# Will this change to a Trainium2 kernel pass its check?

The kernel runs 3 model parts in a row (internlm, longf, tinymoe) on the 8 cores of one Trainium2 chip. It is written with Tile and Bass and kept as a source tree under src/, which a build step joins into one file. The check builds it, runs it in the instruction-level simulator with the race detector on, and compares the outputs with a reference. The source before the change passes.

## The change

~~~diff
--- a/src/common/program.py
+++ b/src/common/program.py
@@ -12,10 +12,10 @@
         self.stream = Stream(tc, self.marks)
         self.flips = Banks(self.arena, [0, 1])
         self.pairs = Banks(self.arena, [2, 3])
-        self.wide = Banks(self.arena, [2, 3, 4, 5], width=2)
+        self.wide = Banks(self.arena, [4, 5, 6, 7], width=2)
         self.turns = Banks(self.arena, [5, 4])
         self.mixes = Banks(self.arena, [5])
-        self.heads = Banks(self.arena, [6])
+        self.heads = Banks(self.arena, [6, 7])
         self.outputs = Banks(self.arena, [7])
         self.near = Banks(self.arena, [2, 3], width=2)
         self.scores = Banks(self.arena, [4, 5])
--- a/src/internlm/attention.py
+++ b/src/internlm/attention.py
@@ -2,7 +2,7 @@
 from src.common.pe import chain, flip
 from src.common.softmax import softmax
 from src.common.types import BF16, F32, P
-from src.internlm.config import HEAD, QUERIES, SCALE
+from src.internlm.config import HEAD, QUERIES, SCALE, TILES
 BANK_TILES = 4
 def score(k, plan, i, g):
     ring = k.pairs if i < BANK_TILES else k.wide
@@ -21,7 +21,7 @@
 def flip_weights(k, plan, i):
     count = i + 1
     turned = plan.weightsT.take()
-    for g, engine in enumerate(("dve", "act")):
+    for g, engine in enumerate(("act" if count == TILES else "dve", "act")):
         bank = k.turns.take("turn", [P, count, P], BF16)
         flip(k.nc, bank, [plan.weighted[i][g][:, j, :] for j in range(count)], k.consts.ident)
         copy(k.nc, engine, turned[:, :count, g, :], bank[:])
--- a/src/internlm/config.py
+++ b/src/internlm/config.py
@@ -10,6 +10,7 @@
 QKV = (QUERIES + 2) * HEAD
 WEIGHTS = (("w_q", QUERIES * HEAD), ("w_k", HEAD), ("w_v", HEAD))
 CHUNKS = 2
+ANGLE_PARTS = (range(1), range(1, TILES))
 COLUMNS = 256
 READERS = 3
 
--- a/src/internlm/loads.py
+++ b/src/internlm/loads.py
@@ -1,22 +1,26 @@
 from src.common.stream import Load
 from src.common.types import P
-from src.internlm.config import CHUNKS, QUERIES, STEPS, TILES, WEIGHTS
+from src.internlm.config import ANGLE_PARTS, CHUNKS, QUERIES, STEPS, TILES, WEIGHTS
 def projection_loads(k, plan, c):
     size = STEPS // CHUNKS
     for (name, _), tile in zip(WEIGHTS, plan.w[c]):
         src = k.ins[f"internlm_{name}"][:, :].rearrange("(p s) n -> p s n", s=STEPS)
         yield Load(tile, tile[:], src[:, c * size : (c + 1) * size, :])
+def angle_loads(k, plan, part):
+    rows = slice(ANGLE_PARTS[part][0] * P, (ANGLE_PARTS[part][-1] + 1) * P)
+    for name, tile in zip(("cos", "sin"), plan.angles[part]):
+        yield Load(tile, tile[:], k.ins[f"internlm_{name}"][rows, :].rearrange("(i p) e -> p i e", p=P))
 def first_loads(k, plan):
-    queues = ("scalar", "scalar", "sync", "sync", "sync")
-    x = [Load(plan.x[i], plan.x[i][:], k.ins["internlm_x"][i * P : (i + 1) * P, :], queues[i]) for i in range(TILES)]
+    x = [Load(plan.x[i], plan.x[i][:], k.ins["internlm_x"][i * P : (i + 1) * P, :], "sync" if i else "scalar") for i in range(TILES)]
     yield x[0]
     yield Load(plan.gain, plan.gain[:], k.ins["internlm_g_a"][:].rearrange("(p s) -> p s", s=STEPS), "scalar")
     yield from projection_loads(k, plan, 0)
     yield x[1]
+    yield from angle_loads(k, plan, 0)
     yield from projection_loads(k, plan, 1)
-    yield from x[2:]
-    for name, tile in (("cos", plan.cos), ("sin", plan.sin)):
-        yield Load(tile, tile[:], k.ins[f"internlm_{name}"][:, :].rearrange("(i p) e -> p i e", p=P), "gpsimd")
+    yield x[2]
+    yield from angle_loads(k, plan, 1)
+    yield from x[3:]
 def output_loads(k, plan):
     src = k.ins["internlm_w_o"][:, :].rearrange("(r g p) n -> p r g n", g=QUERIES, p=P)
     yield Load(plan.w_o, plan.w_o[:], src, "gpsimd")
--- a/src/internlm/plan.py
+++ b/src/internlm/plan.py
@@ -1,7 +1,7 @@
-from src.common.arena import A, C, D, Ring
+from src.common.arena import A, B, C, D, Ring
 from src.common.memory import GATHERED, WORK, WORK_END, X_OWN, Y_ALL
 from src.common.types import BF16, CORES, F32, P
-from src.internlm.config import CHUNKS, COLUMNS, HEAD, QUERIES, STEPS, TILES, TURNED, WEIGHTS, WIDTH
+from src.internlm.config import ANGLE_PARTS, CHUNKS, COLUMNS, HEAD, QUERIES, STEPS, TILES, TURNED, WEIGHTS, WIDTH
 ORDER = (1, 2, 3, 4, 0)
 class Plan:
     def __init__(self, k):
@@ -17,15 +17,16 @@
         self.xT = Ring(a, "xT", [P, STEPS, P], BF16, D, 2, "attn1")
         self.mix_all = [a.sbuf("mix_all", [P, CORES, QUERIES, P], BF16, GATHERED + 4096 * i, "load-proj1") for i in tiles]
         self.w_o = a.sbuf("w_o", [P, CORES, QUERIES, COLUMNS], BF16, D + 28_672, "load-proj1")
-        self.y = Ring(a, "y", [P, COLUMNS], BF16, D, 3, "proj1-attn2")
+        self.y = Ring(a, "y", [P, COLUMNS], BF16, B + 24_576, 3, "proj1-attn2")
         self.x_own = a.sbuf("x_own", [P, TILES, COLUMNS], BF16, X_OWN, "load-proj1")
         self.y_all = [a.sbuf("y_all", [P, CORES, COLUMNS], BF16, Y_ALL + 4096 * ORDER.index(i), "load-attn2") for i in tiles]
         self.junk = Ring(a, "junk", [P, WIDTH], BF16, A + 24_576, 1, "load")
         self.gain_wide = a.sbuf("gain_wide", [P, STEPS], F32, A + 28_672, "load")
         s = k.area(WORK, WORK_END)
         self.gain = s.take("gain", [P, STEPS], BF16, "load-attn1")
-        self.cos = s.take("cos", [P, TILES, HEAD // 2], BF16, "load-attn1")
-        self.sin = s.take("sin", [P, TILES, HEAD // 2], BF16, "load-attn1")
+        self.angles = [
+            [s.take(name, [P, len(part), HEAD // 2], BF16, "load-attn1") for name in ("cos", "sin")] for part in ANGLE_PARTS
+        ]
         self.root = s.take("root", [P, TILES], F32, "load-attn1")
         self.mean_square = s.take("mean_square", [P, TILES], F32, "load-attn1")
         self.raw = s.ring("raw", [P, TURNED, HEAD], BF16, 1, "attn1")
@@ -38,4 +39,7 @@
         self.small = s.ring("small", [P, 4, QUERIES], F32, 4, "attn1")
         self.mix = s.ring("mix", [P, QUERIES, P], BF16, 3, "attn1")
         self.flipped, self.projected, self.heads, self.weighted, self.landed = {}, {}, {}, {}, {}
+    def angles_of(self, i):
+        part = next(n for n, tiles in enumerate(ANGLE_PARTS) if i in tiles)
+        return [t[:, i - ANGLE_PARTS[part][0], :] for t in self.angles[part]]
 
--- a/src/internlm/qkv.py
+++ b/src/internlm/qkv.py
@@ -23,8 +23,9 @@
     scaled(nc, "act", raw[:].rearrange("t h e -> t (h e)"), qkv[:, 0 : TURNED * HEAD], root)
     scaled(nc, "act", plan.v[:, i, :], qkv[:, TURNED * HEAD :], root)
     pairs, straight, crossed, out = (t.rearrange("t h (two e) -> t h two e", two=2) for t in (raw[:], part[:, 0], part[:, 1], qk[:]))
-    cos = plan.cos[:, i, :].unsqueeze(1).unsqueeze(1).to_broadcast([P, TURNED, 2, HEAD // 2])
-    sin = plan.sin[:, i, :].unsqueeze(1).to_broadcast([P, TURNED, HEAD // 2])
+    cos, sin = plan.angles_of(i)
+    cos = cos.unsqueeze(1).unsqueeze(1).to_broadcast([P, TURNED, 2, HEAD // 2])
+    sin = sin.unsqueeze(1).to_broadcast([P, TURNED, HEAD // 2])
     nc.vector.tensor_tensor(straight, pairs, cos, ALU.mult)
     for half in range(2):
         nc.vector.tensor_tensor(crossed[:, :, half, :], pairs[:, :, 1 - half, :], sin, ALU.mult)
--- a/src/longf/near.py
+++ b/src/longf/near.py
@@ -34,6 +34,7 @@
     layer_norm(k.nc, out, z, gain, bias, EPS, plan.scratch.take(), plan.near_wide[:], k.consts.half[:], begun)
 def end_projection(k, plan):
     wide_chain(k, plan.near_out, [(plan.near_mix_all[:, r, :], plan.w_o[:, r, :]) for r in range(WORKERS)], False, True)
+def norm_mid(k, plan):
     norm(k, plan, plan.near_mid[:], plan.near_out[:, 0:WIDTH], "a")
 def flip_mid(k, plan):
     bank = k.flips.take("flip", [P, STEPS, NEAR], BF16)
--- a/src/schedule.py
+++ b/src/schedule.py
@@ -73,6 +73,7 @@
         near_steps = (
             lambda: near.begin_projection(k, p, self.one),
             lambda: near.end_projection(k, p),
+            lambda: near.norm_mid(k, p),
             lambda: near.flip_mid(k, p),
             lambda: near.lift(k, p),
             lambda: near.begin_lower(k, p),
--- a/src/score.py
+++ b/src/score.py
@@ -49,33 +49,28 @@
 load_lower = step("load_lower")
 INTERNLM = (
     stats(0), flip(0), stats(1), fold(0), fold(1), load_w_o(), load_biases(), load_rows(), load_lift(0),
-    project(0, 0), project(0, 1), flip(1), project(0, 2), project(0, 3), stats(2),
-    load_heads(), project(1, 0), project(1, 1), flip_heads(0), project(1, 2), flip(2), weigh(0), project(1, 3),
-    stats(3),
-    project(2, 0), flip_weights(0), project(2, 1), flip_heads(1), mix(0), project(2, 2), flip(3), weigh(1),
-    project(2, 3), stats(4), late_consts(),
-    project(3, 0), flip_weights(1), project(3, 1), flip_heads(2), mix(1), project(3, 2), flip(4), weigh(2),
-    project(3, 3),
-    project(4, 0), flip_weights(2), project(4, 1), flip_heads(3), mix(2), project(4, 2), weigh(3), project(4, 3),
-    warm(3), flip_weights(3),
-    flip_heads(4), mix(3), output(1), output(2), weigh(4), output(3),
+    project(0, 0), project(0, 1), flip(1), project(0, 2), project(0, 3), stats(2), load_heads(),
+    project(1, 0), project(1, 1), flip(2), project(1, 2), flip_heads(0), weigh(0), project(1, 3), stats(3),
+    project(2, 0), project(2, 1), flip_heads(1), flip_weights(0), flip(3), weigh(1), mix(0), project(2, 2), project(2, 3),
+    late_consts(),
+    project(3, 0), flip_heads(2), flip_weights(1), project(3, 1), mix(1), weigh(2), flip(4), project(3, 2), project(3, 3),
+    flip_weights(2), flip_heads(3), mix(2), weigh(3), output(1), project(4, 0), project(4, 1), flip_weights(3), mix(3),
+    stats(4), output(2), project(4, 2), output(3), project(4, 3),
 )
 CROSSING = (
-    links(0), flip2(0), project2(0), flip_heads2(0), flip2(1), project2(1), flip_heads2(1), near_consts(),
+    links(0), flip2(0), flip2(1), project2(0), project2(1), flip_heads2(0), flip_heads2(1), flip_heads(4), near_consts(),
 )
 LONGF = (
-    flip2(2), store(1, 2, 3), project2(2), flip_heads2(2), near_attend(0), near(0), flip_weights(4), near_attend(1),
-    near_attend(2), mix(4), output(0), spread_norm(0), spread_norm(1), weigh2(0),
-    near(1), mark(2), load_lift(1, after=2), warm(2),
-    near(2), near(3), near(4), near(5), output(4), weigh2(1), near(6), load_step_biases(), load_small(),
-    spread_norm(2), spread_norm(3), flip_weights2(0), mix2(0), load_own(), near(7), links(1), load_lift(2, after=3),
-    load_lower(0, after=3), store(4, 0), load_lower(1, after=3), warm(2),
+    flip2(2), store(1, 2, 3), project2(2), flip_heads2(2), near_attend(0), near(0), near_attend(1), near_attend(2),
+    spread_norm(0), spread_norm(1), weigh(4), near(1), mark(2), load_lift(1, after=2), flip_weights(4), near(2), mix(4),
+    output(0), near(3), near(4), near(5), near(6), weigh2(0), output(4), load_step_biases(), load_small(),
+    near(7), links(1), spread_norm(2), spread_norm(3), weigh2(1), flip_weights2(0), mix2(0), flip2(3), project2(3), load_own(),
+    near(8), load_lift(2, after=3), load_lower(0, after=3), store(4, 0), load_lower(1, after=3), warm(2),
 )
 TINYMOE = (
-    tokens3(0), tokens3(1), flip2(3), lift(0, 0), flip_weights2(1), project2(3), lift(0, 1), mix2(1), tokens3(2),
-    flip_heads2(3), lift(0, 2), weigh2(2), lift(0, 3), gate(0), load_lift(3), flip_weights2(2), weigh2(3), lift(1, 0),
-    mix2(2), lift(1, 1), lift(1, 2), flip_weights2(3), lift(1, 3), gate(1), mix2(3), load_lower(2), load_lift(4),
-    own(0),
+    tokens3(0), tokens3(1), flip_heads2(3), lift(0, 0), weigh2(2), flip_weights2(1), lift(0, 1), mix2(1), tokens3(2),
+    lift(0, 2), weigh2(3), lift(0, 3), gate(0), load_lift(3), flip_weights2(2), lift(1, 0), mix2(2), lift(1, 1),
+    flip_weights2(3), lift(1, 2), mix2(3), own(0), lift(1, 3), gate(1), load_lower(2), load_lift(4),
     lower(0), load_lower(3), expert(2), load_lower(4), own(1), expert(3), own(2), expert(4),
     own_lift(0), own_lift(1), own_lift(2), own_lower(0), own_lower(1), own_lower(2), own_lower(3), own_lower(4),
     own_lower(5), own(3), lower(4), finish(0), own(4), finish(1), finish(2),
--- a/src/tinymoe/plan.py
+++ b/src/tinymoe/plan.py
@@ -5,7 +5,7 @@
 MATRIX = 12_288
 PLACES = (
     (A, "attn1-moe", A + 2 * MATRIX, "attn1-moe"),
-    (B, "load-moe", B + 2 * MATRIX, "load-moe"),
+    (B, "load-moe", B + 2 * MATRIX, "crit2-moe"),
     (C + MATRIX, "ffn2-moe", C, "moe"),
     (A, "moe2", A + 2 * MATRIX, "moe2"),
     (B, "moe2", B + 2 * MATRIX, "moe2"),
~~~

## Review

The diff moves PSUM banks, rings and stage ranges in several files. How does src/common/arena.py place tiles, banks and rings, and how does it treat stage ranges that overlap?

~~~text
$ cat -n src/common/arena.py | sed -n '1,64p'
1	from math import prod
2	from src.common.types import BYTES
3	SLOT = 36_864
4	A, B, C, D = (n * SLOT for n in range(4))
5	SMALL = 4 * SLOT
6	END = 212_800
7	BANK = 2048
8	PHASES = ("load", "attn1", "proj1", "attn2", "crit2", "ffn2", "moe", "moe2", "out")
9	def size_of(shape, dtype):
10	    return -(-prod(shape[1:]) * BYTES[dtype] // 32) * 32
11	class Arena:
12	    def __init__(self, tc, stack):
13	        self.pool = stack.enter_context(tc.sbuf_pool(name="arena", bufs=1))
14	        self.banks = stack.enter_context(tc.psum_pool(name="banks", bufs=1))
15	        self.spots = []
16	        self.count = 0
17	    def fresh(self, name):
18	        self.count += 1
19	        return f"{name}_{self.count}"
20	    def claim(self, name, at, size, life):
21	        first, last = (PHASES.index(x) for x in (life.split("-") * 2)[:2])
22	        assert at % 32 == 0 and at + size <= END, (name, at, size)
23	        for other, lo, hi, since, until in self.spots:
24	            clash = at < hi and lo < at + size and first <= until and since <= last
25	            assert not clash, f"{name} and {other} share bytes"
26	        self.spots.append((name, at, at + size, first, last))
27	    def put(self, name, shape, dtype, at):
28	        label = self.fresh(name)
29	        return self.pool.tile(list(shape), dtype, name=label, tag=label, offset=at)
30	    def sbuf(self, name, shape, dtype, at, life):
31	        self.claim(name, at, size_of(shape, dtype), life)
32	        return self.put(name, shape, dtype, at)
33	    def psum(self, name, shape, dtype, bank):
34	        assert bank + -(-prod(shape[1:]) * BYTES[dtype] // BANK) <= 8, name
35	        label = self.fresh(name)
36	        return self.banks.tile(list(shape), dtype, name=label, tag=label, offset=bank * BANK)
37	class Area:
38	    def __init__(self, arena, start, end):
39	        self.arena, self.at, self.end = arena, start, end
40	    def _room(self, name, shape, dtype, count=1):
41	        at = self.at
42	        self.at += size_of(shape, dtype) * count
43	        assert self.at <= self.end, f"{name} ends at {self.at}, past {self.end}"
44	        return at
45	    def take(self, name, shape, dtype, life):
46	        return self.arena.sbuf(name, shape, dtype, self._room(name, shape, dtype), life)
47	    def ring(self, name, shape, dtype, count, life):
48	        return Ring(self.arena, name, shape, dtype, self._room(name, shape, dtype, count), count, life)
49	class Banks:
50	    def __init__(self, arena, banks, width=1):
51	        self.arena, self.places, self.turn = arena, banks[::width], 0
52	    def take(self, name, shape, dtype):
53	        bank = self.places[self.turn % len(self.places)]
54	        self.turn += 1
55	        return self.arena.psum(name, shape, dtype, bank)
56	class Ring:
57	    def __init__(self, arena, name, shape, dtype, at, count, life):
58	        self.arena, self.name, self.shape, self.dtype, self.at, self.count, self.turn = arena, name, list(shape), dtype, at, count, 0
59	        self.size = size_of(shape, dtype)
60	        arena.claim(name, at, self.size * count, life)
61	    def take(self):
62	        at = self.at + self.size * (self.turn % self.count)
63	        self.turn += 1
64	        return self.arena.put(self.name, self.shape, self.dtype, at)
~~~

arena.py showed that claim refuses tiles whose declared bytes and phases both overlap, as well as an offset off the multiples of 32 or an end past END, that put places each taken tile at an explicit offset, and that Banks steps through banks[::width] without a claim. How does schedule.py turn each score step into instructions?

~~~text
$ cat -n src/schedule.py | sed -n '1,80p'
1	from contextlib import ExitStack
2	from src import score
3	from src.common.exchange import exchange
4	from src.common.pe import keep_warm
5	from src.common.program import Program
6	from src.common.types import F32, P
7	from src.internlm import attention as attention1
8	from src.internlm import loads as loads1
9	from src.internlm import output as output1
10	from src.internlm import qkv as qkv1
11	from src.internlm import tokens as tokens1
12	from src.internlm.config import STEPS as STEPS1
13	from src.internlm.config import TILES as TILES1
14	from src.internlm.plan import Plan as Plan1
15	from src.longf import attention as attention2
16	from src.longf import loads as loads2
17	from src.longf import near, own
18	from src.longf import qkv as qkv2
19	from src.longf import tokens as tokens2
20	from src.longf.plan import Plan as Plan2
21	from src.tinymoe import experts as experts3
22	from src.tinymoe import loads as loads3
23	from src.tinymoe import output as output3
24	from src.tinymoe import tokens as tokens3
25	from src.tinymoe.pipeline import Pipeline
26	from src.tinymoe.plan import Plan as Plan3
27	QUARTER = STEPS1 // 4
28	LATER_SENDS = 14
29	class Schedule:
30	    def __init__(self, k):
31	        self.k, self.core, self.pool_core = k, k.nc.sync.partition_id(), k.nc.gpsimd.partition_id()
32	        self.one, self.two, self.three = Plan1(k), Plan2(k), Plan3(k)
33	        self.links = ExitStack()
34	        self.link = self.mark = None
35	        self.steps = self.internlm() | self.longf() | self.tinymoe()
36	    def connect(self, outs, sends, stream=None, spare=0):
37	        self.links.close()
38	        self.link = self.links.enter_context(exchange(self.k.tc, outs, sends, stream, spare))
39	    def play(self, steps):
40	        for step in steps:
41	            self.mark = step.after
42	            self.steps[step.name](*step.numbers)
43	    def load(self, loads):
44	        self.k.stream.load(loads, self.mark)
45	    def begin(self):
46	        self.load(loads1.first_loads(self.k, self.one))
47	        self.connect([t[:] for t in self.one.mix_all[:-1] + self.one.y_all[1:-1]], 3 * TILES1 - 5, spare=LATER_SENDS)
48	    def internlm(self):
49	        k, p = self.k, self.one
50	        return {
51	            "load_w_o": lambda: self.load(loads1.output_loads(k, p)),
52	            "stats": lambda i: tokens1.statistics(k, p, i, self.pool_core),
53	            "flip": lambda i: tokens1.flip_tokens(k, p, i),
54	            "fold": lambda c: tokens1.fold_gain(k, p, c),
55	            "project": lambda i, q: qkv1.project(k, p, i, range(q * QUARTER, (q + 1) * QUARTER)),
56	            "flip_heads": lambda i: qkv1.flip_heads(k, p, i),
57	            "weigh": lambda i: attention1.weigh(k, p, i),
58	            "flip_weights": lambda i: attention1.flip_weights(k, p, i),
59	            "mix": lambda i: attention1.mix_values(k, self.link, p, i),
60	            "output": lambda i: output1.project_out(k, self.link, p, i),
61	            "store": lambda *tiles: output1.store_output(k, self.link, p, tiles),
62	        }
63	    def longf(self):
64	        k, p = self.k, self.two
65	        def near_links():
66	            last = (self.one.mix_all[-1], self.one.y_all[-1], self.one.y_all[0])
67	            self.connect([t[:] for t in (p.near_mix_all, p.near_parts, p.near_sum, *last)], 8, "near")
68	        def last_links():
69	            arrivals = (p.mix_all, p.midT_all, p.parts, self.three.parts, self.three.y_all)
70	            self.connect([t[:] for t in arrivals], 6, "last")
71	        group = attention2.near_group()
72	        tile = attention2.tile_group
73	        near_steps = (
74	            lambda: near.begin_projection(k, p, self.one),
75	            lambda: near.end_projection(k, p),
76	            lambda: near.flip_mid(k, p),
77	            lambda: near.lift(k, p),
78	            lambda: near.begin_lower(k, p),
79	            lambda: near.lower(k, self.link, p),
80	            lambda: near.sum_parts(k, self.link, p),
~~~

schedule.py lines 39 to 44 play steps in score order and pass each step's after mark to the stream, and lines 47 to 70 open exchanges of fixed send counts. Does common/exchange.py name fixed semaphore counts that the new order of sends could disturb?

~~~text
$ cat -n src/common/exchange.py | sed -n '1,31p'
1	from contextlib import contextmanager
2	from src.common import first
3	from src.common.types import CHIP
4	class Exchange:
5	    def __init__(self, tc, handle, spare):
6	        self.tc, self.handle, self.used, self.sent = tc, handle, spare, []
7	    def _send(self, out, src, **pattern):
8	        sem = self.handle.sems[self.used]
9	        self.used += 1
10	        got = self.handle.remote_dma_broadcast_einops(out, src, remote_sem=sem, **pattern)
11	        self.handle.wait_inc(sem, got, acquire=[out])
12	    def to_first(self, whole, landing, src):
13	        sem = self.handle.sems[self.used]
14	        self.used += 1
15	        self.sent.append((sem, first.send(self.tc, self.handle, sem, landing, src), whole))
16	    def collect(self, store):
17	        first.collect(self.tc, self.handle, self.sent, store)
18	    def gather_from(self, senders, out, src, pattern, landing):
19	        sems = self.handle.sems[self.used : self.used + 2]
20	        self.used += 2
21	        got, gained = first.gather_from(self.tc, self.handle, senders, sems, out, src, pattern, landing)
22	        self.handle.wait_inc(sems[0], got, acquire=[out[:, :senders]])
23	        return sems[1], gained, out[:, senders:]
24	    def gather(self, out, src, pattern, **sizes):
25	        self._send(out, src, repeat=pattern, sizes=sizes)
26	    def scatter(self, out, src, pattern, **sizes):
27	        self._send(out, src, rearrange=pattern, sizes=sizes)
28	@contextmanager
29	def exchange(tc, outs, sends, stream=None, spare=0):
30	    with tc.collective(replica_groups=CHIP, shared_outs=outs, sems=sends + spare, stream=stream) as handle:
31	        yield Exchange(tc, handle, spare)
~~~

What slots and lives does tinymoe/plan.py give the matrices, of which the change shortens the one at B plus twice MATRIX?

~~~text
$ cat -n src/tinymoe/plan.py | sed -n '1,42p'
1	from src.common.arena import A, B, C, D
2	from src.common.memory import GATHERED, WORK, WORK_END, Y_ALL
3	from src.common.types import BF16, CORES, F32, P
4	from src.tinymoe.config import COLUMNS, EXPERTS, HIDDEN, HIDDEN_STEPS, SOURCE_WIDTH, STEPS, TOKENS, WIDTH
5	MATRIX = 12_288
6	PLACES = (
7	    (A, "attn1-moe", A + 2 * MATRIX, "attn1-moe"),
8	    (B, "load-moe", B + 2 * MATRIX, "load-moe"),
9	    (C + MATRIX, "ffn2-moe", C, "moe"),
10	    (A, "moe2", A + 2 * MATRIX, "moe2"),
11	    (B, "moe2", B + 2 * MATRIX, "moe2"),
12	)
13	class Plan:
14	    def __init__(self, k):
15	        a = k.arena
16	        self.gate, self.up, self.down = [], [], []
17	        for lift, lift_life, lower, lower_life in PLACES:
18	            self.gate.append(a.sbuf("gate", [P, STEPS, HIDDEN], BF16, lift, lift_life))
19	            self.up.append(a.sbuf("up", [P, STEPS, HIDDEN], BF16, lift + MATRIX, lift_life))
20	            self.down.append(a.sbuf("down", [P, HIDDEN_STEPS, WIDTH], BF16, lower, lower_life))
21	        s = k.area(Y_ALL, Y_ALL + 12_288)
22	        self.hT = s.take("hT", [P, STEPS, TOKENS], BF16, "moe-moe2")
23	        self.root = s.take("root3", [P, TOKENS], F32, "moe-moe2")
24	        self.factor = s.take("factor", [P, EXPERTS, TOKENS], F32, "moe-moe2")
25	        self.gated = s.ring("gated", [P, HIDDEN_STEPS, TOKENS], F32, 2, "moe-moe2")
26	        self.lifted = s.ring("lifted", [P, HIDDEN_STEPS, TOKENS], F32, 2, "moe-moe2")
27	        self.hidden = s.ring("hidden3", [P, HIDDEN_STEPS, TOKENS], BF16, 2, "moe-moe2")
28	        s = k.area(WORK + 13_824, WORK_END - 1760)
29	        self.mean_square = s.take("mean_square3", [TOKENS, 1], F32, "moe")
30	        self.scale = s.take("scale3", [TOKENS, 1], F32, "moe")
31	        self.high = s.take("high", [TOKENS, 1], BF16, "moe")
32	        self.low = s.take("low", [TOKENS, 1], F32, "moe")
33	        self.scales = s.take("scales", [TOKENS, 2, TOKENS], BF16, "moe")
34	        self.junk = a.sbuf("junk3", [TOKENS, SOURCE_WIDTH], BF16, D, "moe")
35	        s = k.area(Y_ALL - 256, Y_ALL)
36	        self.gain = s.take("gain3", [P, STEPS // 2, 2], BF16, "attn2-moe2")
37	        self.gates = s.take("gates", [TOKENS, EXPERTS], BF16, "attn2-moe2")
38	        s = k.area(GATHERED, GATHERED + 10_240)
39	        self.parts = s.take("parts3", [TOKENS, CORES, COLUMNS], F32, "ffn2-out")
40	        self.y_all = s.take("y3_all", [TOKENS, CORES, COLUMNS], BF16, "ffn2-out")
41	        self.total = s.take("total3", [TOKENS, COLUMNS], BF16, "ffn2-out")
42	        self.part = a.sbuf("part3", [TOKENS, WIDTH], F32, C, "moe2-out")
~~~

The diff inserts one entry in the near_steps tuple. How do the near steps of src/longf/near.py use near_out, the wide chain and marks, given that end_projection is split into two steps?

~~~text
$ cat -n src/longf/near.py | sed -n '1,64p'
1	from src.common.consts import MASKED, keep
2	from src.common.evac import copy
3	from src.common.norms import add_parts, layer_norm
4	from src.common.pe import chain, cut, flip
5	from src.common.types import ALU, BF16, F32, FN, P
6	from src.longf.config import EPS, HIDDEN_STEPS, NEAR, NEAR_PARTS, NORMS, ROW_DOWN, ROW_NORMS, ROW_O, ROWS, STEPS, WIDTH, WINDOW, WORKERS
7	from src.longf.tokens import rows_of
8	ARRIVED = 3
9	COLUMNS = (slice(0, NEAR_PARTS[0]), slice(NEAR_PARTS[0], WIDTH))
10	BANKS = [NEAR, 2 * NEAR_PARTS[0]]
11	def constants(k, plan):
12	    nc = k.nc
13	    for n, pick in enumerate(plan.picks):
14	        nc.gpsimd.memset(pick[:], 1.0)
15	        keep(nc, pick[:], -2, ALU.is_equal, n * P - 1, 1, 0.0)
16	    nc.gpsimd.memset(plan.near_mask[:], 0.0)
17	    keep(nc, plan.near_mask[:], 1, ALU.is_ge, WINDOW - 1, -2, MASKED)
18	    keep(nc, plan.near_mask[:], -1, ALU.is_ge, WINDOW + 1, 2, MASKED)
19	def wide_chain(k, out, pairs, start, stop, banks=COLUMNS):
20	    for columns in banks:
21	        chain(k.nc, out[:, columns], [(lhsT, rhs[:, columns]) for lhsT, rhs in pairs], start=start, stop=stop)
22	def begin_projection(k, plan, before):
23	    out = plan.near_out = k.near.take("near_out", BANKS, F32)
24	    bias = (k.consts.row(ROW_O, ROWS, NEAR), plan.rows[:])
25	    wide_chain(k, out, [bias, *((pick[:], rows_of(before, n)) for n, pick in enumerate(plan.picks))], True, False)
26	def spread_norm(k, plan, n):
27	    for columns, engine in zip(COLUMNS, ("act", "dve")):
28	        out = k.sums.take("spread", [P, columns.stop - columns.start], F32)
29	        chain(k.nc, out[:], [(k.consts.row(ROW_NORMS + n, ROWS, P), plan.rows[:, columns])])
30	        copy(k.nc, engine, plan.norms[:, n, columns], out[:])
31	def norm(k, plan, out, z, which, mark=None):
32	    gain, bias = (plan.norms[:NEAR, NORMS.index(f"{x}_{which}"), :] for x in "gb")
33	    begun = mark and (lambda: k.marks.pass_by(k.nc.vector, mark))
34	    layer_norm(k.nc, out, z, gain, bias, EPS, plan.scratch.take(), plan.near_wide[:], k.consts.half[:], begun)
35	def end_projection(k, plan):
36	    wide_chain(k, plan.near_out, [(plan.near_mix_all[:, r, :], plan.w_o[:, r, :]) for r in range(WORKERS)], False, True)
37	    norm(k, plan, plan.near_mid[:], plan.near_out[:, 0:WIDTH], "a")
38	def flip_mid(k, plan):
39	    bank = k.flips.take("flip", [P, STEPS, NEAR], BF16)
40	    flip(k.nc, bank, cut(plan.near_mid[:]), k.consts.ident)
41	    copy(k.nc, "dve", plan.near_midT[:], bank[:])
42	def lift(k, plan):
43	    bank = k.sums.take("near_hidden", [P, HIDDEN_STEPS, NEAR], F32)
44	    ones = k.consts.ident[0:HIDDEN_STEPS, 0:HIDDEN_STEPS].unsqueeze(2).to_broadcast([HIDDEN_STEPS, HIDDEN_STEPS, NEAR])
45	    k.nc.tensor.matmul(bank[:], lhsT=plan.b_up[:], rhs=ones, start=True, stop=False)
46	    for f in range(HIDDEN_STEPS):
47	        pairs = [(plan.w_up[:, s, f * P : (f + 1) * P], plan.near_midT[:, s, :]) for s in range(STEPS)]
48	        chain(k.nc, bank[:, f, :], pairs, start=False, stop=f == HIDDEN_STEPS - 1)
49	    k.nc.scalar.activation(plan.near_hidden[:], bank[:], FN.Gelu_apprx_tanh)
50	def begin_lower(k, plan):
51	    out = plan.near_down = k.near.take("near_down", BANKS, F32)
52	    bias = (k.consts.row(ROW_DOWN, ROWS, NEAR, k.consts.eighth), plan.rows[:])
53	    wide_chain(k, out, [bias, (k.consts.eighth[:NEAR, :NEAR], plan.near_mid[:])], True, False)
54	def lower(k, link, plan):
55	    pairs = [(plan.near_hidden[:, f, :], plan.w_down[:, f, :]) for f in range(HIDDEN_STEPS)]
56	    for columns, engine in zip(COLUMNS, ("act", "dve")):
57	        wide_chain(k, plan.near_down, pairs, False, True, [columns])
58	        copy(k.nc, engine, plan.near_part[:, columns], plan.near_down[:, columns])
59	    link.scatter(plan.near_parts[:], plan.near_part[:], "R t (S c) -> S t R c")
60	def sum_parts(k, link, plan):
61	    add_parts(k.nc, plan.near_total[:], plan.near_parts[:])
62	    link.gather(plan.near_sum[:], plan.near_total[:], "R t c -> S t R c")
63	def finish(k, plan):
64	    norm(k, plan, plan.near_y[:], plan.near_sum[:].rearrange("t r c -> t (r c)"), "m", ARRIVED)
~~~

The diff moves the wide Banks to 4 to 7 and heads to 6 and 7. Which banks do score, weigh, flip_weights and mix_values of src/internlm/attention.py take?

~~~text
$ cat -n src/internlm/attention.py | sed -n '1,34p'
1	from src.common.evac import copy
2	from src.common.pe import chain, flip
3	from src.common.softmax import softmax
4	from src.common.types import BF16, F32, P
5	from src.internlm.config import HEAD, QUERIES, SCALE
6	BANK_TILES = 4
7	def score(k, plan, i, g):
8	    ring = k.pairs if i < BANK_TILES else k.wide
9	    out = ring.take("score", [P, i + 1, P], F32)
10	    query, keys = plan.qkT[:, i, g, :], plan.qkT[:, :, QUERIES, :]
11	    for first in range(0, i + 1, BANK_TILES):
12	        last = min(first + BANK_TILES, i + 1)
13	        k.nc.tensor.matmul(out[:, first:last, :], lhsT=query, rhs=keys[:, first:last, :], start=True, stop=last <= i)
14	    chain(k.nc, out[:, i, :], [(k.consts.ident[:], k.consts.upto[:])], start=False)
15	    return out
16	def weigh(k, plan, i):
17	    scores = [score(k, plan, i, g)[:].rearrange("t j r -> t (j r)") for g in range(QUERIES)]
18	    tiles = plan.weighted[i] = [plan.weights.take() for _ in range(QUERIES)]
19	    flat = [t[:].rearrange("t j r -> t (j r)")[:, : (i + 1) * P] for t in tiles]
20	    softmax(k.nc, flat, scores, SCALE, plan.small.take()[:])
21	def flip_weights(k, plan, i):
22	    count = i + 1
23	    turned = plan.weightsT.take()
24	    for g, engine in enumerate(("dve", "act")):
25	        bank = k.turns.take("turn", [P, count, P], BF16)
26	        flip(k.nc, bank, [plan.weighted[i][g][:, j, :] for j in range(count)], k.consts.ident)
27	        copy(k.nc, engine, turned[:, :count, g, :], bank[:])
28	    plan.weighted[i] = turned
29	def mix_values(k, link, plan, i):
30	    out = k.mixes.take("mix", [HEAD, QUERIES, P], F32)
31	    chain(k.nc, out[:], [(plan.v[:, j, :], plan.weighted[i][:, j]) for j in range(i + 1)])
32	    mix = plan.mix.take()
33	    copy(k.nc, "act", mix[:], out[:])
34	    link.gather(plan.mix_all[i][:], mix[:], "R e g t -> S e R g t")
~~~

Which bank does project of src/internlm/qkv.py take, and how long does a projection that is split over four quarters hold it?

~~~text
$ cat -n src/internlm/qkv.py | sed -n '1,37p'
1	from src.common.evac import copy, scaled
2	from src.common.pe import flip
3	from src.common.types import ALU, BF16, F32, P
4	from src.internlm.config import CHUNKS, HEAD, QKV, STEPS, TURNED
5	def project(k, plan, i, steps):
6	    if steps[0] == 0:
7	        plan.projected[i] = k.heads.take("qkv", [P, QKV], F32)
8	    out, xT, size = plan.projected[i], plan.flipped[i], STEPS // CHUNKS
9	    for s in steps:
10	        at = 0
11	        for tile in plan.w[s // size]:
12	            width = tile.shape[-1]
13	            start, stop = (s, at) == (0, 0), s == STEPS - 1 and at + width == QKV
14	            rhs = tile[:, s % size, :]
15	            k.nc.tensor.matmul(out[:, at : at + width], lhsT=xT[:, s, :], rhs=rhs, start=start, stop=stop, skip_group_check=True)
16	            at += width
17	    if steps[-1] == STEPS - 1:
18	        turn_heads(k, plan, i)
19	def turn_heads(k, plan, i):
20	    nc = k.nc
21	    root, qkv = plan.root[:, i : i + 1], plan.projected[i]
22	    raw, part, qk = plan.raw.take(), plan.part.take(), plan.qk.take()
23	    scaled(nc, "act", raw[:].rearrange("t h e -> t (h e)"), qkv[:, 0 : TURNED * HEAD], root)
24	    scaled(nc, "act", plan.v[:, i, :], qkv[:, TURNED * HEAD :], root)
25	    pairs, straight, crossed, out = (t.rearrange("t h (two e) -> t h two e", two=2) for t in (raw[:], part[:, 0], part[:, 1], qk[:]))
26	    cos = plan.cos[:, i, :].unsqueeze(1).unsqueeze(1).to_broadcast([P, TURNED, 2, HEAD // 2])
27	    sin = plan.sin[:, i, :].unsqueeze(1).to_broadcast([P, TURNED, HEAD // 2])
28	    nc.vector.tensor_tensor(straight, pairs, cos, ALU.mult)
29	    for half in range(2):
30	        nc.vector.tensor_tensor(crossed[:, :, half, :], pairs[:, :, 1 - half, :], sin, ALU.mult)
31	    for half, op in enumerate((ALU.subtract, ALU.add)):
32	        nc.vector.tensor_tensor(out[:, :, half, :], straight[:, :, half, :], crossed[:, :, half, :], op)
33	    plan.heads[i] = qk
34	def flip_heads(k, plan, i):
35	    bank = k.flips.take("flip", [P, TURNED, P], BF16)
36	    flip(k.nc, bank, [plan.heads[i][:, h, :] for h in range(TURNED)], k.consts.ident)
37	    copy(k.nc, "dve", plan.qkT[:, i], bank[:])
~~~

Where do the tiles of src/internlm/plan.py lie before the change, above all y, xT and weights?

~~~text
$ cat -n src/internlm/plan.py | sed -n '1,40p'
1	from src.common.arena import A, C, D, Ring
2	from src.common.memory import GATHERED, WORK, WORK_END, X_OWN, Y_ALL
3	from src.common.types import BF16, CORES, F32, P
4	from src.internlm.config import CHUNKS, COLUMNS, HEAD, QUERIES, STEPS, TILES, TURNED, WEIGHTS, WIDTH
5	ORDER = (1, 2, 3, 4, 0)
6	class Plan:
7	    def __init__(self, k):
8	        a = k.arena
9	        tiles = range(TILES)
10	        self.x = [a.sbuf("x", [P, WIDTH], BF16, C + 4096 * i, "load-attn1") for i in tiles]
11	        size, at, self.w = STEPS // CHUNKS, C + 20_480, []
12	        for c in range(CHUNKS):
13	            self.w.append([])
14	            for name, width in WEIGHTS:
15	                self.w[c].append(a.sbuf(name, [P, size, width], BF16, at, "load-attn1"))
16	                at += size * width * 2
17	        self.xT = Ring(a, "xT", [P, STEPS, P], BF16, D, 2, "attn1")
18	        self.mix_all = [a.sbuf("mix_all", [P, CORES, QUERIES, P], BF16, GATHERED + 4096 * i, "load-proj1") for i in tiles]
19	        self.w_o = a.sbuf("w_o", [P, CORES, QUERIES, COLUMNS], BF16, D + 28_672, "load-proj1")
20	        self.y = Ring(a, "y", [P, COLUMNS], BF16, D, 3, "proj1-attn2")
21	        self.x_own = a.sbuf("x_own", [P, TILES, COLUMNS], BF16, X_OWN, "load-proj1")
22	        self.y_all = [a.sbuf("y_all", [P, CORES, COLUMNS], BF16, Y_ALL + 4096 * ORDER.index(i), "load-attn2") for i in tiles]
23	        self.junk = Ring(a, "junk", [P, WIDTH], BF16, A + 24_576, 1, "load")
24	        self.gain_wide = a.sbuf("gain_wide", [P, STEPS], F32, A + 28_672, "load")
25	        s = k.area(WORK, WORK_END)
26	        self.gain = s.take("gain", [P, STEPS], BF16, "load-attn1")
27	        self.cos = s.take("cos", [P, TILES, HEAD // 2], BF16, "load-attn1")
28	        self.sin = s.take("sin", [P, TILES, HEAD // 2], BF16, "load-attn1")
29	        self.root = s.take("root", [P, TILES], F32, "load-attn1")
30	        self.mean_square = s.take("mean_square", [P, TILES], F32, "load-attn1")
31	        self.raw = s.ring("raw", [P, TURNED, HEAD], BF16, 1, "attn1")
32	        self.qk = s.ring("qk", [P, TURNED, HEAD], BF16, 1, "attn1")
33	        self.part = s.ring("part", [P, 2, TURNED, HEAD], BF16, 1, "attn1")
34	        self.qkT = s.take("qkT", [P, TILES, TURNED, P], BF16, "attn1")
35	        self.v = s.take("v", [P, TILES, HEAD], BF16, "attn1")
36	        self.weights = s.ring("weights", [P, TILES, P], BF16, 2, "attn1")
37	        self.weightsT = s.ring("weightsT", [P, TILES, QUERIES, P], BF16, 1, "attn1")
38	        self.small = s.ring("small", [P, 4, QUERIES], F32, 4, "attn1")
39	        self.mix = s.ring("mix", [P, QUERIES, P], BF16, 3, "attn1")
40	        self.flipped, self.projected, self.heads, self.weighted, self.landed = {}, {}, {}, {}, {}
~~~

Where do the longf tiles of src/longf/plan.py lie, and over which phases?

~~~text
$ cat -n src/longf/plan.py | sed -n '1,70p'
1	from src.common.arena import D
2	from src.common.memory import BIASES, EARLY, GATHERED, LATE, WEIGHTS2, WORK, WORK_END, X_OWN, Y_ALL
3	from src.common.types import BF16, CORES, F32, P
4	from src.longf.config import HALF, HEADS, HIDDEN_STEPS, NEAR, NEAR_TILES, NORMS, OWN, QKV, ROWS, STEPS, TILES, TOKENS, WIDTH
5	class Plan:
6	    def __init__(self, k):
7	        a = k.arena
8	        s = k.area(WEIGHTS2, X_OWN)
9	        self.w_qkv = s.take("w2_qkv", [P, STEPS, QKV], BF16, "load-attn2")
10	        self.w_o = s.take("w2_o", [P, STEPS, WIDTH], BF16, "load-ffn2")
11	        self.w_up = s.take("w2_up", [P, STEPS, HIDDEN_STEPS * P], BF16, "load-ffn2")
12	        self.w_down = s.take("w2_down", [P, HIDDEN_STEPS, WIDTH], BF16, "load-ffn2")
13	        s = k.area(BIASES, WORK)
14	        self.rows = s.take("rows", [ROWS, WIDTH], BF16, "load-ffn2")
15	        self.b_up = s.take("b_up", [HIDDEN_STEPS, P], BF16, "load-ffn2")
16	        self._attention(k)
17	        self._near(k)
18	        self._own(k)
19	    def _attention(self, k):
20	        s = k.area(EARLY, LATE)
21	        self.weights = s.ring("weights2", [P, 3, P], BF16, 4, "attn2-crit2")
22	        self.weightsT = s.ring("weights2T", [P, 3, P], BF16, 4, "attn2-crit2")
23	        self.small = s.ring("small2", [P, 4, HEADS], F32, 4, "attn2-crit2")
24	        self.qkv = s.take("qkv2", [P, TILES, QKV], BF16, "attn2-crit2")
25	        self.qkT = s.take("qk2T", [P, 2, TOKENS], BF16, "attn2-crit2")
26	        s = k.area(WORK, WORK_END - 1760)
27	        self.mix = s.take("mix2", [P, TOKENS], BF16, "attn2-ffn2")
28	        self.mix_all = s.take("mix2_all", [P, CORES, OWN], BF16, "attn2-ffn2")
29	        self.near_wide = s.take("near_wide", [NEAR, WIDTH], BF16, "crit2")
30	        self.weighted, self.flipped = {}, {}
31	    def _near(self, k):
32	        s = k.area(LATE, LATE + 24_576)
33	        self.xT = s.ring("x2T", [P, STEPS, P], BF16, 2, "attn2")
34	        self.near_mix = s.take("near_mix", [P, NEAR], BF16, "attn2-crit2")
35	        self.near_mix_all = s.take("near_mix_all", [P, CORES, NEAR], BF16, "attn2-crit2")
36	        self.near_mask = s.take("near_mask", [NEAR, NEAR_TILES * P], BF16, "attn2-crit2")
37	        self.picks = [s.take("pick", [P, NEAR], BF16, "attn2-crit2") for _ in range(2)]
38	        self.near_hidden = s.take("near_hidden", [P, HIDDEN_STEPS, NEAR], BF16, "crit2")
39	        self.near_mid = s.take("near_mid", [NEAR, WIDTH], BF16, "crit2")
40	        self.near_midT = s.take("near_midT", [P, STEPS, NEAR], BF16, "crit2")
41	        self.near_part = s.take("near_part", [NEAR, WIDTH], BF16, "crit2")
42	        columns = WIDTH // CORES
43	        self.near_parts = s.take("near_parts", [NEAR, CORES, columns], BF16, "attn2-crit2")
44	        self.near_sum = s.take("near_sum", [NEAR, CORES, columns], F32, "attn2-crit2")
45	        self.near_total = s.take("near_total", [NEAR, columns], F32, "crit2")
46	        s = k.area(D + 1536, GATHERED)
47	        self.norms = s.take("norms", [P, len(NORMS), WIDTH], BF16, "attn2-ffn2")
48	        self.xT_last = k.arena.sbuf("x2T_last", [P, STEPS, P], BF16, GATHERED + 10_240, "ffn2")
49	        s = k.area(WORK_END - 1760, WORK_END)
50	        self.near_y = s.take("near_y", [NEAR, WIDTH], BF16, "crit2-out")
51	        self.scratch = s.ring("scratch2", [P, 24], F32, 2, "crit2-ffn2")
52	    def _own(self, k):
53	        s = k.area(Y_ALL + 12_288, BIASES)
54	        self.part = s.take("part2", [P, CORES, STEPS, OWN], BF16, "ffn2")
55	        self.mid = s.take("mid2", [P, HALF], BF16, "ffn2")
56	        self.midT = s.take("mid2T", [P, STEPS, OWN], BF16, "ffn2")
57	        s = k.area(X_OWN, Y_ALL)
58	        self.sum = s.take("sum2", [P, HALF], F32, "ffn2")
59	        self.total = s.take("total2", [P, STEPS, OWN], BF16, "ffn2")
60	        s = k.area(WEIGHTS2, WEIGHTS2 + 4608)
61	        self.hidden = s.take("hidden2", [P, HIDDEN_STEPS, TOKENS], BF16, "ffn2-out")
62	        self.wide = s.take("wide2", [P, HALF], BF16, "ffn2-out")
63	        self.y = s.take("y2", [P, HALF], BF16, "ffn2-out")
64	        s = k.area(GATHERED + 12_288, GATHERED + 20_480)
65	        self.midT_all = s.take("mid2T_all", [P, CORES, STEPS, OWN], BF16, "attn2-ffn2")
66	        self.x_own = s.take("x2_own", [P, HALF], BF16, "attn2-ffn2")
67	        self.biases = s.take("biases", [P, HIDDEN_STEPS + STEPS], BF16, "attn2-ffn2")
68	        self.eighth = s.take("b_down_eighth", [P, STEPS], F32, "attn2-ffn2")
69	        s = k.area(D + 28_672, D + 36_864)
70	        self.parts = s.take("parts2", [P, CORES, STEPS * OWN], BF16, "attn2-ffn2")
~~~

Mark 3 is passed in near.finish, on vector. Hazards: near_wide of WORK against attn1 tiles, as near(2) now precedes mix(4); y in B; banks 4 to 7; near.finish after links(1). How do project_out and store_output of src/internlm/output.py take y and banks and send, given that y moves to B plus 24576?

~~~text
$ cat -n src/internlm/output.py | sed -n '1,18p'
1	from src.common.first import collect
2	from src.common.pe import chain
3	from src.common.types import ALU, CORES, F32, P
4	from src.internlm.config import COLUMNS, QUERIES, READERS
5	def project_out(k, link, plan, i):
6	    out = k.outputs.take("proj", [P, COLUMNS], F32)
7	    heads = [(r, g) for r in range(CORES) for g in range(QUERIES)]
8	    chain(k.nc, out[:], [(plan.mix_all[i][:, r, g, :], plan.w_o[:, r, g, :]) for r, g in heads])
9	    y = plan.y.take()
10	    k.nc.vector.tensor_tensor(y[:], out[:], plan.x_own[:, i, :], ALU.add)
11	    landing = lambda rank: plan.y_all[i][:, rank, :]
12	    plan.landed[i] = link.gather_from(READERS, plan.y_all[i][:], y[:], "R t c -> S t R c", landing)
13	def store_output(k, link, plan, tiles):
14	    def store():
15	        for i in tiles:
16	            rows = k.outs[0][i * P : (i + 1) * P, :]
17	            k.nc.sync.dma_start(out=rows, in_=plan.y_all[i][:].rearrange("t r c -> t (r c)"))
18	    collect(k.tc, link.handle, [plan.landed[i] for i in tiles], store)
~~~

project_out takes y with link.gather_from as reader. Which values does longf/config.py set for the longf tiles?

~~~text
$ grep -rnE '^[A-Z][A-Z0-9_, ]* = |^def |^    return' src/longf/config.py
1:TOKENS = 512
2:WIDTH = 768
3:TILES = TOKENS // 128
4:HEAD = 64
5:HEADS = 2
6:WORKERS = 6
7:STEPS = WIDTH // 128
8:QKV = 3 * HEADS * HEAD
9:HIDDEN = 3072
10:HIDDEN_STEPS = HIDDEN // 8 // 128
11:OWN = TOKENS // 8
12:HALF = WIDTH // 2
13:SCALE = 0.125
14:EPS = 1e-5
15:WINDOW = 128
16:FIRST_TILE = 1
17:SOURCE_CORES = 3
18:NEAR = 96
19:NEAR_TILES = 3
20:NEAR_PARTS = (512, 256)
21:NORMS = ("g_a", "b_a", "g_m", "b_m")
22:ROW_QKV, ROW_O, ROW_DOWN, ROW_NORMS = 0, 1, 2, 3
23:ROWS = ROW_NORMS + len(NORMS)
~~~

near_wide is at WORK+2048 to 3584 (1024+1024, then 768*2), over raw, qk and part, whose last readers, project(4, 3) for raw and part and flip_heads(4) for qk, come before near(2); v, weightsT lie higher. At which offsets does src/common/memory.py place WORK, WORK_END, EARLY, LATE, GATHERED, WEIGHTS2 and Y_ALL?

~~~text
$ cat -n src/common/memory.py | sed -n '1,11p'
1	from src.common.arena import C, D, END
2	from src.common.program import CONSTANTS_END
3	WEIGHTS2 = CONSTANTS_END
4	X_OWN = WEIGHTS2 + 23_040
5	Y_ALL = X_OWN + 2560
6	BIASES = Y_ALL + 5 * 4096
7	WORK = BIASES + 1792
8	WORK_END = END
9	EARLY = C
10	LATE = C + 12_288
11	GATHERED = D + 8192
~~~

near.finish now reads near_sum after links(1). That the near_sum wait survives links(1) stays open. Does the changed kernel pass?

## Verdict

1. The change reorders steps, moves wide to banks 4-7, heads to 6 and 7 and y to B+24576, splits the angles and splits near step 1.
2. Banks: qkv is held over four quarters. Tile 3 (bank 7) ends before output(1); tile 4 uses bank 6, outputs bank 7 (program.py 18-19). near_out holds 2-3 until near(2), while weigh(4) uses 4-7; the old wide would have waited there.
3. Rings: xT has two slots, qk and weightsT one. In the new score flip_heads(i) precedes project(i+1,3), and mix(i) precedes flip_weights(i+1).
4. norm_mid now precedes mix(4). near_wide spans WORK+2048 to WORK+3584 over raw, qk and part, already read; v starts at WORK+8288, weightsT at WORK+12128.
5. y shares bytes with down[1] and with down[4], whose life is moe2. load_lower(1) follows output(4), store(4, 0) and mark 3.
6. Link counts stay 10 and 8: four mixes plus three outputs times two; then mix(4), two outputs, and three near sends.
7. Open: near_sum is read after links(1). Its wait_inc is traced in near(7), before that; likely sound. This weighs most and likely holds.

Forecast: passes.

## The check

~~~text
tile_stack_internlm_longf_tinymoe.py: 38 modules, 1333 lines
Relative error of output 0 in the simulator: 3.731e-03
Relative error of output 1 in the simulator: 7.224e-03
Relative error of output 2 in the simulator: 8.281e-03
1 passed
~~~

## What the pass rests on

The changed kernel passed, so the question left open, whether near_sum's wait holds after links(1), got no failure; the pass alone does not show why. Weigh(4) now runs between near(0) and near(1). With wide put back on banks 2 to 5, does its first score tile wait for ever on near_out?

The bank list 4 to 7 of wide keeps the score tiles of weigh(4) away from near_out, which begin_projection takes on banks 2 and 3 in near(0). near_out is still written by near(1) and read by near(2), both after weigh(4) in the fixed order. With the old list 2 to 5, the first score of weigh(4) should wait on nc.tensor for near_out's last use, while the end_projection matmuls that precede that use stand behind it on the same engine. Tile's scheduler should find this wait for a tile slot.

~~~diff
--- a/src/common/program.py
+++ b/src/common/program.py
@@ -12,7 +12,7 @@
         self.stream = Stream(tc, self.marks)
         self.flips = Banks(self.arena, [0, 1])
         self.pairs = Banks(self.arena, [2, 3])
-        self.wide = Banks(self.arena, [4, 5, 6, 7], width=2)
+        self.wide = Banks(self.arena, [2, 3, 4, 5], width=2)
         self.turns = Banks(self.arena, [5, 4])
         self.mixes = Banks(self.arena, [5])
         self.heads = Banks(self.arena, [6, 7])
~~~

Deadlock at the build: Tile's scheduler likely reports that the score tile of weigh(4), taken at src/internlm/attention.py line 9, waits for the slot of near_out, which near(1) and near(2) use later.

~~~text
tile_stack_internlm_longf_tinymoe.py: 38 modules, 1333 lines
E   concourse.bass_interp.DeadlockException: Deadlock detected!
E   Tile gates_104_218 (needed by I-4043, InstRemoteWaitInc from src/common/stream.py:19) is waiting for a slot of tag 'gates_104' (without tag= or offset=, a tile's tag is its name) of pool 'arena' (bufs=1); live tiles on the bytes of that tag's free slots: x_own_24_138.
E   Tile score_227_1675 (needed by I-1676, InstMatmult from src/internlm/attention.py:13) is waiting for a slot of tag 'score_227' (without tag= or offset=, a tile's tag is its name) of pool 'banks' (bufs=1); live tiles on the bytes of that tag's free slots: near_out_217_1634.
E   If tiles on the same bytes must be live at the same time, give one of them other bytes, for example with offset= or a larger ring window.
Core 0 deadlocked waiting for tile slot gates_104_218 (space=SB, bytes=4096, tag=Some("gates_104_arena_97")) in I-4043
Core 0 deadlocked waiting for tile slot score_227_1675 (space=PSUM, bytes=524288, tag=Some("score_227_banks_100")) in I-1676
(cores stuck: [0]; every core's waits and its program are in check.log)
1 failed
~~~

## Why

In src/common/program.py the change puts `wide` on banks 4 to 7, so both score tiles of weigh(4) stay off banks 2 and 3. There `near_out`, taken in near(0), is still written by the matmuls of near(1) and read in near(2), and weigh(4) now comes before both. With only `wide` put back on banks 2 to 5, Tile's scheduler stopped the build: the score tile needed by the matmul of src/internlm/attention.py line 13 waited for a slot on which `near_out` was live. The message also names `gates` waiting on `x_own`, which output(0) and output(4), both after weigh(4), read. The runs do not isolate the moved `y`, the split angles or the late read of `near_sum`.

In these versions, weigh(4) on banks 2 to 5 held before near(0) and failed between near(0) and near(1), where banks 4 to 7 held.

Read before the verdict: src/common/arena.py:1-64, src/schedule.py:1-80, src/common/exchange.py:1-31, src/tinymoe/plan.py:1-42, src/longf/near.py:1-64, src/internlm/attention.py:1-34, src/internlm/qkv.py:1-37, src/internlm/plan.py:1-40, src/longf/plan.py:1-70, src/internlm/output.py:1-18, src/common/memory.py:1-11.
